# Will this change to a Trainium2 kernel pass its check?

The kernel runs 3 model parts in a row (loftr, citri, dsdec) on the 8 cores of one Trainium2 chip. It is written with Tile and Bass and kept as a source tree under src/, which a build step joins into one file. The check builds it, runs it in the instruction-level simulator with the race detector on, and compares the outputs with a reference. The source before the change passes.

## The change

~~~diff
--- a/src/common/exchange.py
+++ b/src/common/exchange.py
@@ -51,4 +51,19 @@
     store = k.nc.sync.dma_start(out=out[:, :], in_=every[:, :], cond=k.nc.sync.partition_id() == 0, max_dma_last_dim=512)
     order = mybir.DependencyInfo(mybir.DependencyClass.NoSync, mybir.DependencyReason.DATA)
     k.tc.add_manual_dep(store.ins, behind.name, order, reason="behind the loads")
+def debug(k, dbg, loc):
+    pool = k.nc.gpsimd
+    for arm in pool.switch_core_id(n=CHIP_ARMS):
+        rank = arm.logical % 8
+        if rank:
+            t = target(arm, 0)
+            n = bin(t["dma_engine_mask"]).count("1")
+            pool.remote_sem_update(remote_sem=dbg[rank], local_sem=loc, **t)
+            pool.wait_ge(loc, n)
+            for j in range(1, 8):
+                pool.nop().then_inc(dbg[j], 1)
+def debug_wait(k, dbg, engine):
+    for j in range(1, 8):
+        engine.wait_ge(dbg[j], 1)
+        engine.nop()
 
--- a/src/schedule.py
+++ b/src/schedule.py
@@ -118,10 +118,21 @@
 def run(k):
     n = first(k)
     state.gather(k)
+    k.tc.no_sync_barrier()
+    dbg = [[k.tc.alloc_semaphore(f"dbg{e}_{j}", fresh=True) for j in range(8)] for e in range(2)]
+    loc = [k.tc.alloc_semaphore(f"dloc{e}") for e in range(2)]
+    with k.tc.tile_critical(name="dbg", done={(k.mark[7], 1): [k.a.vr3[:]]}):
+        exchange.debug(k, dbg[0], loc[0])
+        k.nc.gpsimd.keepalive_nop([k.nc.gpsimd.lower_ap(k.a.vr3[:])])
+        k.nc.gpsimd.nop().then_inc(k.mark[7], 1)
+        exchange.debug_wait(k, dbg[0], k.nc.scalar)
+    k.tc.no_sync_barrier()
     n = second(k, n)
     gate.gather(k)
     k.tc.no_sync_barrier()
     with k.tc.tile_critical(name="rows", done={(k.mark[10], 1): [k.y0[:, :], k.a.y0r[:]]}):
+        exchange.debug(k, dbg[1], loc[1])
+        exchange.debug_wait(k, dbg[1], k.nc.scalar)
         out.send(k, k.y0[:, :], (), k.far[0], k.sent[0], k.own[0])
         k.nc.gpsimd.nop().then_inc(k.mark[10], 1)
     n = third(k, n)
~~~

## Review

The change adds a debug exchange of remote semaphore updates to src/common/exchange.py and two callers in src/schedule.py. What do the existing helpers in src/common/exchange.py do, and how do they send, wait and count?

~~~text
$ cat -n src/common/exchange.py | sed -n '1,60p'
1	from concourse import mybir
2	from concourse.libnrt import ArmIdentity
3	from concourse.replica_groups import get_dma_mask_from_physical
4	CHIP_ARMS = 128
5	EVERY = [list(range(8))]
6	def broadcast(tc, *moves):
7	    with tc.collective(replica_groups=EVERY, shared_outs=[dst for dst, _, _ in moves], sems=len(moves)) as cc:
8	        incs = [cc.remote_dma_broadcast_einops(dst, src, remote_sem=recv, **pattern) for (dst, src, pattern), recv in zip(moves, cc.sems)]
9	        for (dst, _, _), recv, inc in zip(moves, cc.sems, incs):
10	            cc.wait_inc(recv, inc, acquire=[dst])
11	GATHER = dict(repeat="R p f -> S p R f")
12	ARMS = 128
13	EVERY = [list(range(8))]
14	def broadcast(tc, *moves):
15	    with tc.collective(replica_groups=EVERY, shared_outs=[dst for dst, _, _ in moves], sems=len(moves)) as cc:
16	        incs = [cc.remote_dma_broadcast_einops(dst, src, remote_sem=recv, **pattern) for (dst, src, pattern), recv in zip(moves, cc.sems)]
17	        for (dst, _, _), recv, inc in zip(moves, cc.sems, incs):
18	            cc.wait_inc(recv, inc, acquire=[dst])
19	GATHER = dict(repeat="R p f -> S p R f")
20	def target(arm, rank, arms):
21	    pa = arms[arm.logical - arm.logical % 8 + rank]
22	    return dict(pid=pa.pnc, routing_id=pa.rid, dma_engine_mask=get_dma_mask_from_physical(arm.pa.phys, pa.phys))
23	ARMS = [ArmIdentity(k, n=CHIP_ARMS) for k in range(CHIP_ARMS)]
24	BY_CORE = {arm.logical: arm for arm in ARMS}
25	def target(arm, rank):
26	    pa = BY_CORE[arm.logical - arm.logical % 8 + rank].pa
27	    return dict(pid=pa.pnc, routing_id=pa.rid, dma_engine_mask=get_dma_mask_from_physical(arm.pa.phys, pa.phys))
28	def engines(arm):
29	    return bin(target(arm, 0)["dma_engine_mask"]).count("1")
30	def arrivals(count):
31	    (total,) = {sum(engines(BY_CORE[c + r]) for r in range(1, 8)) for c in range(0, CHIP_ARMS, 8)}
32	    return total * count
33	def to_rank0(k, places, ready, far, sent):
34	    pool = k.nc.gpsimd
35	    for arm in pool.switch_core_id(n=CHIP_ARMS):
36	        rank = arm.logical % 8
37	        if rank:
38	            for sem, value in ready:
39	                pool.wait_ge(sem, value)
40	            for dst, src in places[rank]:
41	                pool.remote_dma(dst, src, remote_sem=far, local_sem=sent, **target(arm, 0))
42	            pool.wait_ge(sent, engines(arm) * len(places[rank]))
43	            pool.nop().then_inc(far, arrivals(len(places[rank])))
44	def landed(k, every, far, count, own, mark):
45	    sp = k.nc.sync
46	    sp.clobber_nop([sp.lower_ap(every[:, :])])
47	    for sem, value in ((far, arrivals(count)), own):
48	        sp.wait_ge(sem, value)
49	    sp.nop().then_inc(mark, 1)
50	def store(k, every, out, behind):
51	    store = k.nc.sync.dma_start(out=out[:, :], in_=every[:, :], cond=k.nc.sync.partition_id() == 0, max_dma_last_dim=512)
52	    order = mybir.DependencyInfo(mybir.DependencyClass.NoSync, mybir.DependencyReason.DATA)
53	    k.tc.add_manual_dep(store.ins, behind.name, order, reason="behind the loads")
~~~

src/common/exchange.py has to_rank0 at lines 33-43 pair a remote_dma with a local nop that increments far by arrivals, and landed at lines 44-49 wait for that total; the new debug follows a remote_sem_update with local nops that add 1 to each dbg[j], and debug_wait waits for 1. What surrounds the two new places in run of src/schedule.py?

~~~text
$ cat -n src/schedule.py | sed -n '75,150p'
75	                 "wgate wupg", (2, 1, a.kvs[:]), (3, 2, a.qs[:])):
76	        n = e = gate.excite(k, n)
77	        consts.warm(k, 0, 16)
78	        n = gate.forward(k, n)
79	        n = query3.norm(k, n)
80	        n = load3.pads(k, n)
81	        stream.run(k, load3.LAT[4], load3.fourth(k, (k.pe, e.pe)))
82	        n = q = query3.project(k, n, k.mark[2])
83	        n = query3.absorb(k, n, k.mark[3])
84	        n = o = out2.own(k, n)
85	        n = cache.latents(k, n, 3, ((2, 3, 4), (5, 6, 0)), ((k.act, q.act), (k.dve, q.dve), (k.mark[2], 1), (k.mark[3], 2)))
86	        n = cache.rotary(k, n, (7, 3, 5))
87	        n = out2.turn(k, n, o.dve)
88	        close(k, n, k.fin[2])
89	    return n
90	def fourth(k, n):
91	    with section(k, 3, "01234567", "ident eps qall qpad kvall latn lsq gc krt turn latT rotT lat0 P smx PT lat ctxT wuv wupg wdown3 fall y1r",
92	                 (4, 1, k.a.mixs[:]), (8, 1, k.y0[:, :]), rows=k.y1):
93	        n = final.blank(k, n)
94	        n = p = attend.pack(k, n)
95	        stream.run(k, load3.WUP, load3.fifth(k, (k.dve, p.dve)))
96	        out2.send(k, k.y1[:, :], (), k.far[1], k.sent[1], k.own[1])
97	        exchange.landed(k, k.y0, k.far[0], 3, (k.own[0], 48), k.mark[8])
98	        k.nc.tensor.wait_ge(k.act, p.act)
99	        k.nc.tensor.wait_ge(k.dve, p.dve)
100	        n = a = attend.scores(k, n, 0, 1)
101	        n = b = attend.scores(k, n, 1, 1)
102	        n = latent.run(k, n, k.small[10])
103	        k.nc.tensor.wait_ge(k.dve, n.dve)
104	        n = c = attend.scores(k, n, 0, 0)
105	        n = d = attend.scores(k, n, 1, 0)
106	        shifted = []
107	        for t, counts in enumerate(((a.pe, c.pe), (b.pe, d.pe))):
108	            n = softmax.shift(k, n, attend.spans(k, t), k.a.smx[:, t, :], SCALE, counts)
109	            shifted.append(n.dve)
110	        for t in range(2):
111	            n = w = attend.weights(k, n, t, shifted[t])
112	            n = e = softmax.divide(k, n, k.a.P[:, t, :], k.a.smx[:, t, :], w.act)
113	            n = attend.turn(k, n, t, e.dve)
114	        n = attend.context(k, n, k.small[10])
115	        n = attend.mix(k, n, k.mark[4])
116	        close(k, n, k.fin[3])
117	    return n
118	def run(k):
119	    n = first(k)
120	    state.gather(k)
121	    n = second(k, n)
122	    gate.gather(k)
123	    k.tc.no_sync_barrier()
124	    with k.tc.tile_critical(name="rows", done={(k.mark[10], 1): [k.y0[:, :], k.a.y0r[:]]}):
125	        out.send(k, k.y0[:, :], (), k.far[0], k.sent[0], k.own[0])
126	        k.nc.gpsimd.nop().then_inc(k.mark[10], 1)
127	    n = third(k, n)
128	    query3.scatter(k)
129	    n = fourth(k, n)
130	    ffn3.gather_mix(k)
131	    with section(k, 4, "4", "wo3 mixall", (5, 1, k.a.os[:]), (9, 1, k.y1[:, :])) as here:
132	        n = ffn3.oproj(k, n, k.mark[5])
133	        exchange.landed(k, k.y1, k.far[1], 2, (k.own[1], 32), k.mark[9])
134	        close(k, n, k.fin[4])
135	    exchange.store(k, k.y0, k.outs[0], here)
136	    exchange.store(k, k.y1, k.outs[1], here)
137	    ffn3.gather_o(k)
138	    with section(k, 5, "235", "oall x3 xn xnq vc3 xg2 ones11 eps r4 wgate wupg gt ut tt", (6, 1, k.a.hid3[:])):
139	        n = ffn3.norm(k, n)
140	        n = ffn3.gate(k, n, k.mark[6])
141	        close(k, n, k.fin[5])
142	    ffn3.gather_hidden(k)
143	    with section(k, 6, "014", "hidall wdown3 fall fs xn y2T y2r ident"):
144	        n = d = ffn3.down(k, n)
145	        final.send(k, d)
146	        n = final.total(k, n)
147	        close(k, n, k.fin[6])
148	    k.nc.sync.dma_start(out=k.outs[2][:, :], in_=k.a.y2r[:])
~~~

The two new places in run fall within lines 118-127 of src/schedule.py. Where in lib/concourse is remote_sem_update defined, called or simulated?

~~~text
$ grep -rnE remote_sem_update lib/concourse
(library or docs, not printed)
~~~

Hazards: dbg waited at 1 against n increments, a reused k.mark[7], vr3 possibly unwritten, a blocked Pool or Activation queue. Who else in src allocates or uses these semaphores and vr3?

~~~text
$ grep -rnE 'alloc_semaphore|\bmark\b|vr3|fresh|k\.own\b|k\.sent\b' src
src/citri/gate.py:5:def squeeze(k, n, mark):
src/citri/gate.py:8:    nc.gpsimd.tensor_copy(a.e2s[:, 48:72].rearrange("p (b c) -> p b c", b=4), a.y0o[:, :, NEXT]).then_inc(mark, 1)
src/citri/gate.py:10:    nc.gpsimd.tensor_copy(a.e2s[:, 0:48].rearrange("p (b c) -> p b c", b=8), a.yT[:, :, NEXT]).then_inc(mark, 1)
src/citri/gate.py:20:    nc.vector.tensor_copy(a.e2s[:, 72:73], out).then_inc(mark, 1)
src/schedule.py:14:    done = {(k.fin[i], CLOSERS): k.a.pick(names, banks) + ([rows[:, :]] if rows else [])} | {(k.mark[m], value): [tensor] for m, value, tensor in ready}
src/schedule.py:18:                 "vr2 vr2b vc2 gl vr3 gc csb", (0, 4, k.a.ssend[:])):
src/schedule.py:30:        n = kv.state(k, n, k.mark[0])
src/schedule.py:43:                 "wdown wsq wex y0c y0o y0r vr3 vc3 csb cs turn ub mu2 c2 c2q rs3 h3 gb2 hid2 yT ysum ysb wq3 wkv wuk wukT lat latT qs qpad lat0 PT wuv wo3",
src/schedule.py:66:        n = gate.squeeze(k, n, k.mark[1])
src/schedule.py:82:        n = q = query3.project(k, n, k.mark[2])
src/schedule.py:83:        n = query3.absorb(k, n, k.mark[3])
src/schedule.py:85:        n = cache.latents(k, n, 3, ((2, 3, 4), (5, 6, 0)), ((k.act, q.act), (k.dve, q.dve), (k.mark[2], 1), (k.mark[3], 2)))
src/schedule.py:96:        out2.send(k, k.y1[:, :], (), k.far[1], k.sent[1], k.own[1])
src/schedule.py:97:        exchange.landed(k, k.y0, k.far[0], 3, (k.own[0], 48), k.mark[8])
src/schedule.py:115:        n = attend.mix(k, n, k.mark[4])
src/schedule.py:124:    with k.tc.tile_critical(name="rows", done={(k.mark[10], 1): [k.y0[:, :], k.a.y0r[:]]}):
src/schedule.py:125:        out.send(k, k.y0[:, :], (), k.far[0], k.sent[0], k.own[0])
src/schedule.py:126:        k.nc.gpsimd.nop().then_inc(k.mark[10], 1)
src/schedule.py:132:        n = ffn3.oproj(k, n, k.mark[5])
src/schedule.py:133:        exchange.landed(k, k.y1, k.far[1], 2, (k.own[1], 32), k.mark[9])
src/schedule.py:140:        n = ffn3.gate(k, n, k.mark[6])
src/common/arena.py:17:    ("vr3", [32, 128], BF), ("vc3", [128, 32], F32), ("turn", [64, 64], BF), ("gc", [6, 512], BF), ("cs", [64, 2], F32), ("csb", [64, 2], BF),
src/common/arena.py:58:    def put(mark, base, items, room=None):
src/common/arena.py:60:        assert room is None or end <= base + room, (mark, end - base, room)
src/common/arena.py:62:        marks[mark] = end
src/common/exchange.py:44:def landed(k, every, far, count, own, mark):
src/common/exchange.py:49:    sp.nop().then_inc(mark, 1)
src/common/kernel.py:11:        self.pe, self.act, self.dve, self.pool = (tc.alloc_semaphore(f"at_{n}") for n in Counts._fields)
src/common/kernel.py:12:        self.ring = [tc.alloc_semaphore(f"ring{i}") for i in range(RING)]
src/common/kernel.py:13:        self.small = [tc.alloc_semaphore(f"small{i}") for i in range(12)]
src/common/kernel.py:14:        self.fin = [tc.alloc_semaphore(f"fin{i}") for i in range(9)]
src/common/kernel.py:15:        self.far = [tc.alloc_semaphore(f"far{i}", fresh=True) for i in range(3)]
src/common/kernel.py:16:        self.sent = [tc.alloc_semaphore(f"sent{i}") for i in range(3)]
src/common/kernel.py:17:        self.own = [tc.alloc_semaphore(f"own{i}") for i in range(2)]
src/common/kernel.py:20:        self.mark = [tc.alloc_semaphore(f"mark{i}") for i in range(11)]
src/loftr/kv.py:39:def state(k, n, mark):
src/loftr/kv.py:51:        nc.scalar.activation(out=a.ssend[0:64, 2 * h:2 * h + 2, :], in_=p[0:64, :, 0:65], func=AF.Copy).then_inc(mark, 1)
src/loftr/kv.py:53:        nc.vector.tensor_copy(a.ssend[64:128, 2 * h:2 * h + 2, :], p[64:128, :, 64:129]).then_inc(mark, 1)
src/dsdec/query.py:26:def project(k, n, mark):
src/dsdec/query.py:47:    nc.scalar.activation(out=a.kvs[:], in_=kv, func=AF.Copy, scale=a.r3c[:, 0:1]).then_inc(mark, 1)
(52 lines in all)
~~~

k.far carries fresh=True at line 15 of src/common/kernel.py, k.sent and k.own do not, and k.mark has 11 entries; vr3 stands in the tile names of lines 18 and 43 of src/schedule.py. Which mark numbers are used before line 75, and which sections name vr3?

~~~text
$ cat -n src/schedule.py | sed -n '1,75p'
1	from src.citri import conv, ffn, gate
2	from src.citri import load as load2
3	from src.citri import norm as norm2
4	from src.citri import out as out2
5	from src.common import consts, exchange, softmax, stream
6	from src.common.kernel import CLOSERS, START, close
7	from src.dsdec import attend, cache, final, latent
8	from src.dsdec import ffn as ffn3
9	from src.dsdec import load as load3
10	from src.dsdec import query as query3
11	from src.dsdec.config import SCALE
12	from src.loftr import kv, load, mlp, norm, oproj, out, query, state
13	def section(k, i, banks, names, *ready, rows=None):
14	    done = {(k.fin[i], CLOSERS): k.a.pick(names, banks) + ([rows[:, :]] if rows else [])} | {(k.mark[m], value): [tensor] for m, value, tensor in ready}
15	    return k.tc.tile_critical(name=f"section{i}", done=done)
16	def first(k):
17	    with section(k, 0, "01234567", "ident ones5 ones10 ones11 e0 eps edge x vr1 vr1b brow vc1 xh st1 mv1 rs1 hT neg ek kk vv qT sn sd wk wv wq wo wmup wmdown "
18	                 "vr2 vr2b vc2 gl vr3 gc csb", (0, 4, k.a.ssend[:])):
19	        load.start(k)
20	        n = consts.fixed(k, START)
21	        k.nc.tensor.wait_ge(k.dve, 1)
22	        consts.warm(k, 3, 60)
23	        n = h = norm.first(k, n)
24	        n = p = kv.project(k, n, 0, h)
25	        n = h = norm.second(k, n)
26	        n = kv.counts(k, n)
27	        n = kv.activate(k, n, 0, p.pe)
28	        n = p = kv.project(k, n, 1, h)
29	        n = kv.activate(k, n, 1, p.pe)
30	        n = kv.state(k, n, k.mark[0])
31	        n = query.project(k, n)
32	        n = load2.taps(k, n)
33	        n = load2.columns(k, n)
34	        n = load.columns(k, n)
35	        n = consts.means(k, n)
36	        n = state.blank(k, n)
37	        consts.warm(k, 3, 24)
38	        close(k, n, k.fin[0])
39	    return n
40	def second(k, n):
41	    a = k.a
42	    with section(k, 1, "01234567", "ident e0 ones5 ones10 eps edge sall sn sd qT neg mixT x brow wo x1b mu1 c1 c1q rs2 h2 gb1 vc1 vc2 diag wmup hid1 wmdown wup "
43	                 "wdown wsq wex y0c y0o y0r vr3 vc3 csb cs turn ub mu2 c2 c2q rs3 h3 gb2 hid2 yT ysum ysb wq3 wkv wuk wukT lat latT qs qpad lat0 PT wuv wo3",
44	                 (1, 3, a.e2s[:])):
45	        n = load3.columns(k, n)
46	        n = mlp.bias(k, n)
47	        n = norm2.bias(k, n)
48	        n = conv.diagonals(k, n, range(8))
49	        n = t = state.total(k, n)
50	        n = q = query.mix(k, n)
51	        n = o = oproj.run(k, n)
52	        n = mlp.norm(k, n)
53	        n = u = mlp.up(k, n)
54	        n = load3.turn(k, n)
55	        n = mlp.down(k, n)
56	        stream.run(k, load2.WUP, load2.second(k, t.pe, (q.pe, o.pe, u.pe, n.pe)))
57	        n = conv.edges(k, n)
58	        n = c = conv.run(k, n)
59	        n = r = out.turn(k, n)
60	        n = load3.blank(k, n)
61	        n = norm2.run(k, n, c.pe)
62	        n = u = ffn.up(k, n)
63	        stream.run(k, load3.WQ, load3.third(k, u.pe))
64	        n = out.copy(k, n, r.pe)
65	        n = ffn.down(k, n)
66	        n = gate.squeeze(k, n, k.mark[1])
67	        n = cache.keys(k, n)
68	        n = cache.latents(k, n, 0, ((3, 5, 7), (4, 6, 1)), ((k.act, n.act), (k.dve, n.dve)))
69	        consts.warm(k, 0, 20)
70	        close(k, n, k.fin[1])
71	    return n
72	def third(k, n):
73	    a = k.a
74	    with section(k, 2, "01234567", "ident ones5 eps e2r sq sqb vc2 gl wex x3f x3 yT y0o y1T y1r x3q xg vc3 r3 r3c ones10 wq3 wkv qn qr turn wukT lat rot latT rotT "
75	                 "wgate wupg", (2, 1, a.kvs[:]), (3, 2, a.qs[:])):
~~~

Lines 13-75 of src/schedule.py show no use of mark 7, and vr3 is in the done tiles of sections 0 and 1. Which lines of lib/concourse/replica_groups.py, imported at line 3 of src/common/exchange.py, define or use get_dma_mask_from_physical?

~~~text
$ grep -rnE 'get_dma_mask_from_physical|def get_dma_mask|_DMA_MASK|dma_mask =' lib/concourse/replica_groups.py
(library or docs, not printed)
~~~

The grep for remote_sem_update pointed to lib/concourse/kernels/custom_comms/bii_rdh_invariant.py 545 for a raw update: what count does its receiver wait for, and what is said of local_sem?

~~~text
$ cat -n lib/concourse/kernels/custom_comms/bii_rdh_invariant.py | sed -n '515,590p'
(library or docs, not printed)
~~~

bii_rdh_invariant.py 543-550 narrows the mask to its lowest bit to get an increment of one at each end. The grep of replica_groups.py showed uses of the mask function and not its body. Where in lib/concourse is get_dma_mask_from_physical defined, and which lines speak of increments per engine?

~~~text
$ grep -rnE 'def (get_dma_mask_from_physical|dma_engine_first_half_bitmask|dma_engine_second_half_bitmask|get_dma_mask\w*)|per engine|each engine increments|mask_popcount' lib/concourse
(library or docs, not printed)
~~~

The grep pointed to line 719 of lib/concourse/kernels/custom_comms/ring_allgather_16_cores.py, on increments that arrive per engine. What does that kernel say about a single wait against such increments?

~~~text
$ cat -n lib/concourse/kernels/custom_comms/ring_allgather_16_cores.py | sed -n '708,740p'
(library or docs, not printed)
~~~

ring_allgather_16_cores.py 718-726 says remote increments arrive engine by engine. Does any text in lib/concourse say how a wait below the full count of one send is judged?

~~~text
$ grep -rnE '(wait|threshold).{0,60}(partial|part of|fewer|less than|below|smaller|full count|first increment|one of (its|the)).{0,60}|full count' lib/concourse
(library or docs, not printed)
~~~

None of the hits states the detector's rule for a wait below one send's full count. The rows section also calls out.send after the new waits. Which Pool and Activation instructions, waits and semaphores stand in src/loftr/out.py and could block behind the debug waits?

~~~text
$ grep -rnE 'def |wait_ge|then_inc|to_rank0|dma_start|nc\.(scalar|gpsimd|sync)' src/loftr/out.py
3:def turn(k, n):
5:    nc.tensor.wait_ge(k.pool, n.pool)
9:        ins.then_inc(k.pe, 1)
11:def copy(k, n, pe):
13:        k.nc.vector.wait_ge(k.pe, pe - 1 + t)
14:        k.nc.vector.tensor_copy(k.a.y0r[:m, t, :], k.a.bf(4 + t)[:m, 0:512]).then_inc(k.dve, 1)
16:def send(k, every, ready, far, sent, own):
20:        k.nc.sync.wait_ge(sem, value)
22:        k.nc.sync.dma_start(out=dst, in_=src).then_inc(own, 16)
23:    exchange.to_rank0(k, places, ready, far, sent)
~~~

In src/loftr/out.py, send adds SP DMAs and to_rank0 on Pool, with no Activation instruction in the hits. Is the wait for 1 reported as a semaphore race?

## Verdict

1. The change adds 16 fresh dbg semaphores, two loc semaphores, a dbg section and a debug exchange in section rows. Ranks 1-7 send dbg[rank] to rank 0, and scalar waits for 1 on each.
2. Before, landed (exchange.py 44-49) waited on far for arrivals(count), the engines summed over ranks 1-7 times count; to_rank0 (33-43) waited on sent for its own engines times its number of sends, then added arrivals to far by a nop.
3. mark[7]: the grep of src for mark, with schedule.py 13-150, shows no earlier use; its one nop reaches the listed 1. Closed.
4. vr3 is listed at schedule.py 18 and 43, and the keepalive reads it. Its writer was not read; open, low weight.
5. Deadlock: a Pool wait on loc matches the mask count, ranks 1-7 raise their own dbg by nop, and rank 0 needs only sends that stand ahead. no_sync_barrier precedes both sections. No cycle was found; likely closed.
6. Heaviest: increments arrive per engine (ring_allgather_16_cores.py 718-722), and bii_rdh_invariant.py 543-550 masks to one bit to get 1. debug keeps the whole mask, likely several engines, so wait_ge(dbg[j], 1) on rank 0 can be met by any of them, and the rest are not ordered with that wait. The mask width and the detector's rule were not shown, so this stays open and likely fires as a semaphore race.

Forecast: semaphore race.

## The check

~~~text
tile_stack_loftr_citri_dsdec.py: 34 modules, 1432 lines
E   concourse.bass_interp.WorkerRaceCondition: Worker process crashed during simulation: 1 (exit code 1)
E   Worker 1 raised bass_rust.SemaphoreRace: Activation (I-1736) waits for semaphore $155 dbg0_1 >= 1, which can be met part-way through core 1 (I-627) (incremented it to 16): on hardware the wait may pass before all of it has landed.
1 failed
~~~

## Finding the cause

The check confirmed the forecast semaphore race: Activation waits for dbg0_1 >= 1 while core 1 (I-627) increments it to 16. Does check.log show only this message, or other waits, warnings or semaphore limits from the build?

~~~text
$ grep -rnE 'Race|dbg|dloc|[Ww]arn|semaphore|I-627|I-1736' check.log
30:bass_rust.SemaphoreRace: Activation (I-1736) waits for semaphore $155 dbg0_1 >= 1, which can be met part-way through core 1 (I-627) (incremented it to 16): on hardware the wait may pass before all of it has landed.
44:E   concourse.bass_interp.WorkerRaceCondition: Worker process crashed during simulation: 1 (exit code 1)
45:E   Worker 1 raised bass_rust.SemaphoreRace: Activation (I-1736) waits for semaphore $155 dbg0_1 >= 1, which can be met part-way through core 1 (I-627) (incremented it to 16): on hardware the wait may pass before all of it has landed.
~~~

The message names a full count of 16 for one sender, which fits a mask of 16 engines. Where in lib/concourse/kernels/custom_comms is a mask cut to one engine for a sem-only update, as bii_rdh_invariant.py 550 does, and with what wait?

~~~text
$ grep -rnE '& -|single-engine|one_engine|lowest.*(bit|engine)|dma_engine_mask=1' lib/concourse/kernels/custom_comms
(library or docs, not printed)
~~~

check.log repeats this one race and shows no other, and several library kernels cut a mask to its lowest bit for sem-only updates. Cutting the mask in debug makes the send raise dbg by 1, equal to the nop increment and the wait. Does the changed kernel pass with the mask cut in debug?

The message names worker 1, core 0: Activation (I-1736) waits for dbg0_1 >= 1, while core 1 (I-627) raises it to 16. In src/common/exchange.py the new debug sends remote_sem_update with the whole dma_engine_mask of target(arm, 0), and one increment comes from each engine of that mask, 16 in the message. debug_wait waits for 1, so the first of the 16 can release Activation while the other 15 are still to land. The old landed waited for arrivals(count), the full sum. The line in the change that set it off is engine.wait_ge(dbg[j], 1), against the full mask. One engine in the mask makes the send's full count 1, the value that the nops of ranks 1 to 7 also add.

~~~diff
--- a/src/common/exchange.py
+++ b/src/common/exchange.py
@@ -57,6 +57,7 @@
         rank = arm.logical % 8
         if rank:
             t = target(arm, 0)
+            t["dma_engine_mask"] &= -t["dma_engine_mask"]
             n = bin(t["dma_engine_mask"]).count("1")
             pool.remote_sem_update(remote_sem=dbg[rank], local_sem=loc, **t)
             pool.wait_ge(loc, n)
~~~

Each signal now raises dbg[rank] on rank 0 by 1 and loc by 1, n becomes 1, and every dbg wait for 1 is a full count. The race on dbg0_1 should be gone and the same holds for dbg1; the kernel likely passes.

~~~text
tile_stack_loftr_citri_dsdec.py: 34 modules, 1433 lines
Relative error of output 0 in the simulator: 2.718e-03
Relative error of output 1 in the simulator: 3.209e-03
Relative error of output 2 in the simulator: 4.538e-03
1 passed
~~~

## Why

In src/common/exchange.py, debug sent remote_sem_update from ranks 1 to 7 with the whole mask of target(arm, 0), and debug_wait made Activation wait for dbg[j] >= 1. The check named worker 1, core 0: the wait for dbg0_1 >= 1 could be met part-way through core 1's update, which incremented it to 16. Cutting the mask to its lowest bit, the single edit, left that wait at 1, and the check passed. The edit also lowered n, the count awaited on loc, and the failing message named dbg0_1 alone, so the runs do not show whether dbg1 would have failed by itself. In these runs a wait for 1 against a remote update of 16 failed, while waits for the full remote count held: arrivals(count) in landed, and 1 against a one-engine mask in the passing debug.

Read before the verdict: src/common/exchange.py:1-60, src/schedule.py:75-150, src/schedule.py:1-75, lib/concourse/kernels/custom_comms/bii_rdh_invariant.py:515-590, lib/concourse/kernels/custom_comms/ring_allgather_16_cores.py:708-740.
